# Will this change to a Trainium2 kernel pass its check?

The kernel runs 3 model parts in a row (wan, longf, mobilellm) on the 8 cores of one Trainium2 chip. It is written with Tile and Bass and kept as a source tree under src/, which a build step joins into one file. The check builds it, runs it in the instruction-level simulator with the race detector on, and compares the outputs with a reference. The source before the change passes.

## The change

~~~diff
--- a/src/wan/mod.py
+++ b/src/wan/mod.py
@@ -43,6 +43,8 @@
     nc, sb, vecs = kit.nc, kit.sb, kit.bank16(6)[:, 0:93]
     s.dve.after(s.pe, s.pe.did(nc.tensor.transpose(vecs, sb["vec_rows"][:, :], sb["ident"][0:93, 0:93])))
     s.dve.did(nc.vector.tensor_copy(sb["vecs"][:], vecs))
+    s.dve.after(s.dve)
+    s.dve.did(nc.vector.tensor_scalar(out=sb["vecs"][:, 12:24], in0=sb["vecs"][:, 12:24], scalar1=1.0, scalar2=None, op0=ALU.add))
     s.finish(s.dve, sb["vecs"], kit.ps[3])
     s.finish(s.pe, sb["vec_rows"], sb["ident"])
 def first(kit, s):
@@ -60,11 +62,10 @@
     return gather(kit, [rows(kit, "mod_a")], "R p f -> S (R p) f")
 def apply_first(kit, s, psum):
     nc, sb = kit.nc, kit.sb
-    add_up(kit, s, sb["mod_a_rows"][:, 0, :], psum)
-    s.dve.after(s.pe)
-    s.dve.did(nc.vector.tensor_tensor(out=sb["mod"][:, 0:24], in0=psum, in1=sb["vecs"][:, 0:24], op=ALU.add))
-    s.dve.after(s.dve)
-    return s.dve.did(nc.vector.tensor_scalar(out=sb["mod"][:, 12:24], in0=sb["mod"][:, 12:24], scalar1=1.0, scalar2=None, op0=ALU.add))
+    nc.tensor.matmul(psum, lhsT=sb["mod_a_rows"][:, 0, :], rhs=sb["halves"][:], start=True, stop=False)
+    s.act.after(s.pe, s.pe.did(nc.tensor.matmul(psum, lhsT=sb["ident_f"][:], rhs=sb["vecs"][:, 0:24], start=False, stop=True)))
+    s.finish(s.pe, sb["vecs"])
+    return s.act.did(nc.scalar.activation(sb["mod"][:, 0:24], psum, ACT.Copy))
 def second(kit, s, cols, half):
     partial(kit, s, ["w_mod_b0", "w_mod_b1", "w_mod_b2"], 1, range(12 * half, 12 * half + 12), cols, half == 1)
 def second_out(kit, s, cols, psum):
--- a/src/wan/norm.py
+++ b/src/wan/norm.py
@@ -14,92 +14,88 @@
         s.load("load_d", kit.sb[name], half(kit.sb[name], kit.ins[f"wan_{name}"], pid % 2, 0, 4), engine)
 def tile(kit, i):
     return kit.sb[f"x_half{i // 2}"][:, i % 2, :]
+class Measure:
+    def __init__(self, kit, s):
+        self.kit, self.s, self.roots = kit, s, {}
+        self.st = [kit.sb["ln_stat"][:, 21 * i:21 * i + 21] for i in range(C.TILES)]
+    def look(self, i):
+        for c in range(3):
+            stats(self.s, tile(self.kit, i), self.st[i], c, 3)
+        self.seen = moments(self.s, self.st[i], 3)
+        return self.seen
+    def root(self, i, seen):
+        self.s.act.after(self.s.dve, seen)
+        self.roots[i] = rsqrt(self.s, self.st[i][:, 20:21], self.st[i][:, 19:20], "eps6")
+    def divide(self, i):
+        self.s.dve.after(self.s.act, self.roots[i])
+        normalize(self.s, tile(self.kit, i), tile(self.kit, i), self.st[i][:, 18:19], self.st[i][:, 20:21])
+    def divide_by_act(self, i):
+        nc, (act, dve), mean, rstd = self.kit.nc, (self.s.act, self.s.dve), self.st[i][:, 18:19], self.st[i][:, 20:21]
+        dve.after(act, self.roots[i])
+        act.after(dve, dve.did(nc.vector.tensor_scalar(out=mean, in0=mean, scalar1=rstd, scalar2=-1.0, op0=ALU.mult, op1=ALU.mult)))
+        act.did(nc.scalar.activation(tile(self.kit, i), tile(self.kit, i), ACT.Identity, scale=rstd, bias=mean))
 def measure(kit):
     nc, sb = kit.nc, kit.sb
     with mod.spread_first(kit):
         with section(kit, "wan modulation a, norm") as s:
-            act, dve = s.act, s.dve
-            st = [sb["ln_stat"][:, 21 * i:21 * i + 21] for i in range(C.TILES)]
-            ends = {}
-            def look(i, other=None):
-                for c in range(3):
-                    stats(s, tile(kit, i), st[i], c, 3)
-                    if c == 0 and other is not None:
-                        mean, rstd = st[other][:, 18:19], st[other][:, 20:21]
-                        dve.after(act, ends[other])
-                        act.after(dve, dve.did(nc.vector.tensor_scalar(out=mean, in0=mean, scalar1=rstd, scalar2=-1.0, op0=ALU.mult, op1=ALU.mult)))
-                        act.did(nc.scalar.activation(tile(kit, other), tile(kit, other), ACT.Identity, scale=rstd, bias=mean))
-                moments(s, st[i], 3)
-                act.after(dve)
-                rsqrt(s, st[i][:, 20:21], st[i][:, 19:20], "eps6")
-                ends[i] = act.n
-            def divide(i):
-                dve.after(act, ends[i])
-                normalize(s, tile(kit, i), tile(kit, i), st[i][:, 18:19], st[i][:, 20:21])
+            x = Measure(kit, s)
             mod.condition(kit, s)
             nc.scalar.preload_act_table_set(EXP_SET)
             warm(kit, s, 2, 8)
-            look(0)
-            look(1, 0)
+            x.root(0, x.look(0))
+            seen = x.look(1)
+            x.divide_by_act(0)
+            x.root(1, seen)
             mod.vectors(kit, s)
             mod.first(kit, s)
-            s.sp.after(dve)
+            s.sp.after(s.dve)
             s.prefetch(2)
             load_rope(kit, s, nc.sync, kit.pid_sp)
             s.load("load_b", sb["mem"], [(sb["mem"][:], kit.ins["wan_mem"][:, :])])
             consts.load_pick(kit, s, nc.sync, kit.pid_sp)
-            look(2, 1)
-            s.finish(act, sb["x_half0"])
-            look(3)
-            divide(2)
-            divide(3)
-            s.finish(dve, sb["x_half1"])
-            s.finish(act, sb["ln_stat"], sb["eps6"])
+            x.divide_by_act(1)
+            s.finish(s.dve, sb["ln_stat"])
+            s.finish(s.act, sb["x_half0"], sb["ln_stat"], sb["eps6"])
             s.finish(s.pe, sb["heat"], kit.ps[1])
 class Turned:
     def __init__(self, kit, s):
-        self.kit, self.s, self.turned, self.emptied = kit, s, {}, {}
+        self.kit, self.s, self.turned, self.emptied, self.free = kit, s, {}, {}, {}
     def begin(self):
         kit, s = self.kit, self.s
-        warm(kit, s, 4, 14)
+        warm(kit, s, 4, 8)
         ready = mod.apply_first(kit, s, kit.bank(7)[:, 0:24])
-        s.act.after(s.dve, ready)
-        s.dve.after(s.dve, ready)
-        s.refill(s.dve, ready, "w_cq1")
+        self.free[7] = (s.act, ready)
+        s.refill(s.act, ready, "w_cq1")
+        return ready
+    def bank(self, b, k):
+        return 4 + k % 4 if b else k % 8
     def psum(self, b, k):
-        return self.kit.bank16(4 * b + k % 4)[:, 0:256]
+        return self.kit.bank16(self.bank(b, k))[:, 0:256]
     def turn(self, b, k):
         kit, pe = self.kit, self.s.pe
-        if k >= 4:
-            pe.after(*self.emptied[b, k - 4])
+        if self.bank(b, k) in self.free:
+            pe.after(*self.free[self.bank(b, k)])
         for a in range(2):
             last = kit.nc.tensor.transpose(self.psum(b, k)[:, a * 128:(a + 1) * 128], tile(kit, 2 * b + a)[:, k * 128:(k + 1) * 128], kit.sb["ident"][:])
         self.turned[b, k] = pe.did(last)
-    def modulate(self, b, k):
-        nc, sb, line, p = self.kit.nc, self.kit.sb, self.s.act if (k % 5 in (0, 2) if b else k < 8) else self.s.dve, self.psum(b, k)
+    def modulate(self, b, k, line):
+        nc, sb, p = self.kit.nc, self.kit.sb, self.psum(b, k)
         scale, shift, out = sb["mod"][:, 12 + k:13 + k], sb["mod"][:, k:k + 1], sb[f"h_t{b}"][:, k, :]
         line.after(self.s.pe, self.turned[b, k])
         if line is self.s.dve:
             n = line.did(nc.vector.tensor_scalar(out=out, in0=p, scalar1=scale, scalar2=shift, op0=ALU.mult, op1=ALU.add))
         else:
             n = line.did(nc.scalar.activation(out, p, ACT.Identity, scale=scale, bias=shift))
-        self.emptied[b, k] = (line, n)
-        self.s.touch(line, 4 * b + k % 4)
-    def run(self, b, ahead, step):
-        for k in range(C.KT + ahead):
-            if k < C.KT:
-                self.turn(b, k)
-                step()
-            if k >= ahead:
-                self.modulate(b, k - ahead)
+        self.emptied[b, k] = self.free[self.bank(b, k)] = (line, n)
+        self.s.touch(line, self.bank(b, k))
     def wait(self, b):
         for line in (self.s.act, self.s.dve):
             self.s.pe.after(line, max(n for (tiles, _), (by, n) in self.emptied.items() if tiles == b and by is line))
     def finish(self):
         s, sb = self.s, self.kit.sb
-        s.finish(s.pe, sb["x_half0"], sb["x_half1"], sb["ident"], sb["halves"], sb["mod_a_rows"], sb["heat"])
-        s.finish(s.dve, sb["mod"], sb["vecs"], sb["h_t0"], sb["h_t1"])
-        s.finish(s.act, sb["h_t0"], sb["h_t1"])
+        s.finish(s.pe, sb["x_half0"], sb["x_half1"], sb["ident"], sb["ident_f"], sb["halves"], sb["mod_a_rows"], sb["heat"])
+        s.finish(s.dve, sb["mod"], sb["h_t0"], sb["h_t1"], sb["x_half1"], sb["ln_stat"])
+        s.finish(s.act, sb["mod"], sb["h_t0"], sb["h_t1"], sb["ln_stat"], sb["eps6"])
 def rope_tables(kit, s):
     nc, sb = kit.nc, kit.sb
     for a in range(2):
--- a/src/wan/qkv.py
+++ b/src/wan/qkv.py
@@ -5,6 +5,7 @@
 from src.wan import config as C, memkv, mod, norm
 from src.wan.bias import bias_row
 QUERIES, KEYS = 0, 1
+BY_ACT = 7
 def project(kit, s, name, i, psum, step=lambda k: None):
     w = [s.weights(f"w_{name}{j}") for j in range(2)] if i == 0 else [kit.stream.get(f"w_{name}{j}") for j in range(2)]
     if name != "v":
@@ -53,13 +54,28 @@
     s.finish(s.dve, sb["raw"], sb["rope_a"], sb["rope_b"], sb["rot"], sb[gain], sb["cos2"], sb["sin2"])
 def queries(kit):
     with section(kit, "wan queries") as s:
-        tiles, at, left = norm.Turned(kit, s), [kit.bank(i)[:, 0:C.G] for i in range(C.TILES)], iter(range(C.KT))
+        tiles, x, at, left = norm.Turned(kit, s), norm.Measure(kit, s), [kit.bank(i)[:, 0:C.G] for i in range(C.TILES)], iter(range(C.KT))
+        act, dve = s.act, s.dve
         def turn(k):
             if k % 2 == 0 and (j := next(left, None)) is not None:
                 tiles.turn(1, j)
-                tiles.modulate(1, j)
-        tiles.begin()
-        tiles.run(0, 3, lambda: None)
+                tiles.modulate(1, j, act if j % 5 in (0, 2) else dve)
+        seen = [x.look(i) for i in (2, 3)]
+        ready = tiles.begin()
+        for k in range(8):
+            tiles.turn(0, k)
+        for k in range(BY_ACT):
+            tiles.modulate(0, k, act)
+            if k in (2, 4):
+                x.root(1 + k // 2, seen[k // 2 - 1])
+        for k in range(8, C.KT):
+            tiles.turn(0, k)
+        dve.after(act, ready)
+        for k in range(BY_ACT, C.KT):
+            tiles.modulate(0, k, dve)
+        for i in (2, 3):
+            x.divide(i)
+        s.pe.after(dve)
         for _ in range(2):
             turn(0)
         tiles.wait(0)
~~~

## Review

Nothing has been printed yet beyond the change itself, which moves the layer-norm of x_half1 from the measure section to the queries section and rewrites mod.apply_first. What does src/wan/norm.py hold before the change, from its helpers to Turned?

~~~text
$ cat -n src/wan/norm.py | sed -n '1,80p'
1	from src.common import consts
2	from src.common.base import ACT, ALU, EXP_SET
3	from src.common.lines import section
4	from src.common.norms import moments, normalize, rsqrt, stats
5	from src.common.warm import warm
6	from src.wan import config as C, mod
7	from src.wan.tokens import half
8	def load(kit, s, piece, *queues):
9	    x = kit.sb[f"x_half{piece}"]
10	    for i, (engine, pid) in enumerate(queues):
11	        s.load(f"load_x{piece}", x, half(x, kit.ins["wan_x"], pid % 2, 2 * piece, 2)[i::len(queues)], engine)
12	def load_rope(kit, s, engine, pid):
13	    for name in ("cos", "sin"):
14	        s.load("load_d", kit.sb[name], half(kit.sb[name], kit.ins[f"wan_{name}"], pid % 2, 0, 4), engine)
15	def tile(kit, i):
16	    return kit.sb[f"x_half{i // 2}"][:, i % 2, :]
17	def measure(kit):
18	    nc, sb = kit.nc, kit.sb
19	    with mod.spread_first(kit):
20	        with section(kit, "wan modulation a, norm") as s:
21	            act, dve = s.act, s.dve
22	            st = [sb["ln_stat"][:, 21 * i:21 * i + 21] for i in range(C.TILES)]
23	            ends = {}
24	            def look(i, other=None):
25	                for c in range(3):
26	                    stats(s, tile(kit, i), st[i], c, 3)
27	                    if c == 0 and other is not None:
28	                        mean, rstd = st[other][:, 18:19], st[other][:, 20:21]
29	                        dve.after(act, ends[other])
30	                        act.after(dve, dve.did(nc.vector.tensor_scalar(out=mean, in0=mean, scalar1=rstd, scalar2=-1.0, op0=ALU.mult, op1=ALU.mult)))
31	                        act.did(nc.scalar.activation(tile(kit, other), tile(kit, other), ACT.Identity, scale=rstd, bias=mean))
32	                moments(s, st[i], 3)
33	                act.after(dve)
34	                rsqrt(s, st[i][:, 20:21], st[i][:, 19:20], "eps6")
35	                ends[i] = act.n
36	            def divide(i):
37	                dve.after(act, ends[i])
38	                normalize(s, tile(kit, i), tile(kit, i), st[i][:, 18:19], st[i][:, 20:21])
39	            mod.condition(kit, s)
40	            nc.scalar.preload_act_table_set(EXP_SET)
41	            warm(kit, s, 2, 8)
42	            look(0)
43	            look(1, 0)
44	            mod.vectors(kit, s)
45	            mod.first(kit, s)
46	            s.sp.after(dve)
47	            s.prefetch(2)
48	            load_rope(kit, s, nc.sync, kit.pid_sp)
49	            s.load("load_b", sb["mem"], [(sb["mem"][:], kit.ins["wan_mem"][:, :])])
50	            consts.load_pick(kit, s, nc.sync, kit.pid_sp)
51	            look(2, 1)
52	            s.finish(act, sb["x_half0"])
53	            look(3)
54	            divide(2)
55	            divide(3)
56	            s.finish(dve, sb["x_half1"])
57	            s.finish(act, sb["ln_stat"], sb["eps6"])
58	            s.finish(s.pe, sb["heat"], kit.ps[1])
59	class Turned:
60	    def __init__(self, kit, s):
61	        self.kit, self.s, self.turned, self.emptied = kit, s, {}, {}
62	    def begin(self):
63	        kit, s = self.kit, self.s
64	        warm(kit, s, 4, 14)
65	        ready = mod.apply_first(kit, s, kit.bank(7)[:, 0:24])
66	        s.act.after(s.dve, ready)
67	        s.dve.after(s.dve, ready)
68	        s.refill(s.dve, ready, "w_cq1")
69	    def psum(self, b, k):
70	        return self.kit.bank16(4 * b + k % 4)[:, 0:256]
71	    def turn(self, b, k):
72	        kit, pe = self.kit, self.s.pe
73	        if k >= 4:
74	            pe.after(*self.emptied[b, k - 4])
75	        for a in range(2):
76	            last = kit.nc.tensor.transpose(self.psum(b, k)[:, a * 128:(a + 1) * 128], tile(kit, 2 * b + a)[:, k * 128:(k + 1) * 128], kit.sb["ident"][:])
77	        self.turned[b, k] = pe.did(last)
78	    def modulate(self, b, k):
79	        nc, sb, line, p = self.kit.nc, self.kit.sb, self.s.act if (k % 5 in (0, 2) if b else k < 8) else self.s.dve, self.psum(b, k)
80	        scale, shift, out = sb["mod"][:, 12 + k:13 + k], sb["mod"][:, k:k + 1], sb[f"h_t{b}"][:, k, :]
~~~

Those lines showed the old measure and the first part of Turned; in the change, measure keeps no finish for x_half1 on DVE, and finish(act, ln_stat) remains there while Turned.finish repeats it. What do Line.after, did, finish, refill and touch do in src/common/lines.py?

~~~text
$ cat -n src/common/lines.py | sed -n '1,80p'
1	from contextlib import contextmanager
2	class Line:
3	    def __init__(self, engine, sem):
4	        self.engine, self.sem, self.n = engine, sem, 0
5	    def did(self, inst, by=1):
6	        inst.then_inc(self.sem, by)
7	        self.n += by
8	        return self.n
9	    def after(self, line, n=None):
10	        self.engine.wait_ge(line.sem, line.n if n is None else n)
11	class Section:
12	    def __init__(self, kit):
13	        nc, sem = kit.nc, kit.sems
14	        self.kit, self.done, self.loaded, self.read, self.groups, self.touched, self.recent = kit, {}, {}, {}, {}, {}, []
15	        self.pe, self.dve, self.act = Line(nc.tensor, sem["pe"]), Line(nc.vector, sem["dve"]), Line(nc.scalar, sem["act"])
16	        self.pool, self.sp = Line(nc.gpsimd, sem["pool"]), Line(nc.sync, sem["sp"])
17	    def finish(self, line, *tensors, n=None):
18	        self.done.setdefault((line.sem, line.n if n is None else n), []).extend(t[:] for t in tensors)
19	    def claim(self, line, *tensors):
20	        line.engine.clobber_nop([line.engine.lower_ap(t[:]) for t in tensors])
21	    def touch(self, line, *banks):
22	        for bank in banks:
23	            self.touched[line.sem, bank // 2] = line.n
24	    def load(self, group, tensor, parts, engine=None, reads=()):
25	        engine = engine or self.kit.nc.sync
26	        sem = self.kit.sems[group]
27	        entry = self.groups.setdefault(group, [sem, 0, []])
28	        for dst, src in parts:
29	            engine.dma_start(out=dst, in_=src).then_inc(sem, 16)
30	            entry[1] += 16
31	        entry[2] += [tensor, *reads]
32	    def weights(self, name, line=None):
33	        stream = self.kit.stream
34	        slot = stream.slot(name)
35	        if slot in self.loaded:
36	            (line or self.pe).engine.wait_ge(stream.sems[slot], self.loaded[slot])
37	        return stream.get(name)
38	    def drop(self, name, line=None, n=None, hold=False):
39	        stream, line = self.kit.stream, line or self.pe
40	        self.read[stream.slot(name)] = (line, line.n if n is None else n)
41	        stream.release(name)
42	        if not hold:
43	            self.refill()
44	    def release(self, name):
45	        self.kit.stream.release(name)
46	    def refill(self, line=None, n=None, upto=None, pace=None):
47	        stream = self.kit.stream
48	        if line:
49	            self.sp.after(line, n)
50	        while (slot := stream.free(upto)) is not None:
51	            if slot in self.read:
52	                self.sp.after(*self.read[slot])
53	            if pace and len(self.recent) >= pace:
54	                self.sp.engine.wait_ge(*self.recent[-pace])
55	            self.loaded[slot] = stream.issue(self.loaded.get(slot, 0))
56	            self.recent.append((stream.sems[slot], self.loaded[slot]))
57	    def prefetch(self, count, engine=None):
58	        stream = self.kit.stream
59	        for _ in range(count):
60	            slot = stream.free(None)
61	            self.loaded[slot] = stream.issue(engine=engine)
62	    def keep(self, *names, line=None):
63	        stream, line = self.kit.stream, line or self.pe
64	        for name in names:
65	            self.read[stream.slot(name)] = (line, line.n)
66	    def close(self):
67	        stream = self.kit.stream
68	        for slot, (line, n) in self.read.items():
69	            if slot not in self.loaded:
70	                self.finish(line, stream.slots[slot], n=n)
71	        for (sem, pair), n in self.touched.items():
72	            self.done.setdefault((sem, n), []).append(self.kit.ps[pair][:])
73	        for line in (self.pe, self.dve, self.act, self.pool, self.sp):
74	            if line.n:
75	                self.done.setdefault((line.sem, line.n), [])
76	        for sem, n, tensors in self.groups.values():
77	            self.done.setdefault((sem, n), []).extend(t[:] for t in tensors)
78	        for slot, n in self.loaded.items():
79	            self.done.setdefault((stream.sems[slot], n), []).append(stream.slots[slot][:])
80	@contextmanager
~~~

Lines 5 to 10 of src/common/lines.py showed semaphore counts with did and after, and lines 21 to 23 and 71 to 72 showed that touch records one count per semaphore and pair of banks. What do mod.vectors, first, apply_first, add_up and second_out in src/wan/mod.py read and write?

~~~text
$ cat -n src/wan/mod.py | sed -n '1,80p'
1	from src.common.base import ACT, ALU, BF
2	from src.common.exchange import gather
3	from src.common.lines import section
4	from src.wan import config as C
5	def load_cond(kit, s, engine):
6	    s.load("load_l", kit.sb["cond_row"], [(kit.sb["cond_row"][:], kit.ins["wan_cond"][:, :])], engine)
7	def load_vectors(kit, s, engine):
8	    sb, ins = kit.sb, kit.ins
9	    rows, blocks = sb["vec_rows"], lambda x: x.rearrange("(a b) -> a b", b=128)
10	    s.load("load_a", rows, [
11	        (rows[0:72, :], blocks(ins["wan_b_mod"][:])), (rows[72:89, :], blocks(ins["wan_b_up"][0:2176])),
12	        (rows[89:90, :], blocks(ins["wan_b_up"][2112:2240])), (rows[90:93, :], blocks(ins["wan_b_v"][:])),
13	    ], engine)
14	def partial(kit, s, names, per, blocks, psum, last_of_all=True):
15	    views = [s.weights(n) for n in names]
16	    for b in blocks:
17	        for k in range(3):
18	            w = views[k // per][:, k % per, b * 128:b * 128 + 128]
19	            last = kit.nc.tensor.matmul(psum[:, b:b + 1], lhsT=w, rhs=kit.sb["cond"][:, k:k + 1], start=k == 0, stop=k == 2)
20	    s.pe.did(last)
21	    for n in names if last_of_all else ():
22	        s.drop(n, hold=True)
23	def rows_out(kit, s, cols, psum, rows, psum_out):
24	    nc, parts = kit.nc, rows.shape[1]
25	    s.dve.after(s.pe)
26	    s.dve.did(nc.vector.tensor_copy(cols, psum))
27	    s.pe.after(s.dve)
28	    for i in range(parts):
29	        last = nc.tensor.transpose(psum_out[:, 128 * i:128 * i + 128], cols[:, 12 * i:12 * i + 12], kit.sb["ident_f"][:])
30	    s.dve.after(s.pe, s.pe.did(last))
31	    s.dve.did(nc.vector.tensor_copy(rows, psum_out.rearrange("p (a f) -> p a f", a=parts)))
32	def add_up(kit, s, rows, psum):
33	    return s.pe.did(kit.nc.tensor.matmul(psum, lhsT=rows, rhs=kit.sb["halves"][:], start=True, stop=True))
34	def condition(kit, s):
35	    nc, sb, (pe, act), cond = kit.nc, kit.sb, (s.pe, s.act), kit.bank(7)[:, 0:3]
36	    for k in range(3):
37	        last = nc.tensor.matmul(cond[:, k:k + 1], lhsT=sb["cond_row"][0:1, k * 128:k * 128 + 128], rhs=sb["ones_sq"][0:1, 0:1], start=True, stop=True)
38	    act.after(pe, pe.did(last))
39	    act.did(nc.scalar.activation(sb["cond"][:], cond, ACT.Silu))
40	    s.finish(act, kit.ps[3])
41	    s.finish(pe, sb["cond_row"], sb["ones_sq"])
42	def vectors(kit, s):
43	    nc, sb, vecs = kit.nc, kit.sb, kit.bank16(6)[:, 0:93]
44	    s.dve.after(s.pe, s.pe.did(nc.tensor.transpose(vecs, sb["vec_rows"][:, :], sb["ident"][0:93, 0:93])))
45	    s.dve.did(nc.vector.tensor_copy(sb["vecs"][:], vecs))
46	    s.finish(s.dve, sb["vecs"], kit.ps[3])
47	    s.finish(s.pe, sb["vec_rows"], sb["ident"])
48	def first(kit, s):
49	    sb = kit.sb
50	    cols, rows = kit.bank(5)[:, 0:12], kit.bank(4)[0:12, 0:128]
51	    s.pe.after(s.act, 1)
52	    partial(kit, s, ["w_mod_a0", "w_mod_a1"], 2, range(12), cols)
53	    rows_out(kit, s, sb["mod_a"][:], cols, sb["mod_a_row"][:], rows)
54	    s.finish(s.dve, sb["mod_a"], sb["mod_a_row"], kit.ps[2])
55	    s.finish(s.pe, sb["cond"], sb["ident_f"])
56	def rows(kit, name):
57	    flat = lambda x: x[:].rearrange("p a f -> p (a f)")
58	    return flat(kit.sb[f"{name}_rows"]), flat(kit.sb[f"{name}_row"])
59	def spread_first(kit):
60	    return gather(kit, [rows(kit, "mod_a")], "R p f -> S (R p) f")
61	def apply_first(kit, s, psum):
62	    nc, sb = kit.nc, kit.sb
63	    add_up(kit, s, sb["mod_a_rows"][:, 0, :], psum)
64	    s.dve.after(s.pe)
65	    s.dve.did(nc.vector.tensor_tensor(out=sb["mod"][:, 0:24], in0=psum, in1=sb["vecs"][:, 0:24], op=ALU.add))
66	    s.dve.after(s.dve)
67	    return s.dve.did(nc.vector.tensor_scalar(out=sb["mod"][:, 12:24], in0=sb["mod"][:, 12:24], scalar1=1.0, scalar2=None, op0=ALU.add))
68	def second(kit, s, cols, half):
69	    partial(kit, s, ["w_mod_b0", "w_mod_b1", "w_mod_b2"], 1, range(12 * half, 12 * half + 12), cols, half == 1)
70	def second_out(kit, s, cols, psum):
71	    sb = kit.sb
72	    rows_out(kit, s, sb["mod_b"][:], cols, sb["mod_b_row"][:], psum)
73	    s.finish(s.dve, sb["mod_b"], sb["mod_b_row"], kit.ps[2], kit.ps[3])
74	    s.finish(s.pe, sb["cond"], sb["ident_f"])
75	def sums(kit, s):
76	    nc, sb, psum = kit.nc, kit.sb, kit.bank(6)[:, 0:48]
77	    for i in range(2):
78	        add_up(kit, s, sb["mod_b_rows"][:, i, :], psum[:, 24 * i:24 * i + 24])
79	    s.dve.after(s.pe)
80	    order = lambda x, names: x.rearrange(f"p ({names} b) -> p t i b", t=2, i=2)
~~~

Lines 78 to 80 of src/wan/norm.py were the last seen of Turned; its remaining methods and rope_tables are not yet read. Which lines after 80 use banks or x_half tiles?

~~~text
$ cat -n src/wan/norm.py | sed -n '80,130p'
80	        scale, shift, out = sb["mod"][:, 12 + k:13 + k], sb["mod"][:, k:k + 1], sb[f"h_t{b}"][:, k, :]
81	        line.after(self.s.pe, self.turned[b, k])
82	        if line is self.s.dve:
83	            n = line.did(nc.vector.tensor_scalar(out=out, in0=p, scalar1=scale, scalar2=shift, op0=ALU.mult, op1=ALU.add))
84	        else:
85	            n = line.did(nc.scalar.activation(out, p, ACT.Identity, scale=scale, bias=shift))
86	        self.emptied[b, k] = (line, n)
87	        self.s.touch(line, 4 * b + k % 4)
88	    def run(self, b, ahead, step):
89	        for k in range(C.KT + ahead):
90	            if k < C.KT:
91	                self.turn(b, k)
92	                step()
93	            if k >= ahead:
94	                self.modulate(b, k - ahead)
95	    def wait(self, b):
96	        for line in (self.s.act, self.s.dve):
97	            self.s.pe.after(line, max(n for (tiles, _), (by, n) in self.emptied.items() if tiles == b and by is line))
98	    def finish(self):
99	        s, sb = self.s, self.kit.sb
100	        s.finish(s.pe, sb["x_half0"], sb["x_half1"], sb["ident"], sb["halves"], sb["mod_a_rows"], sb["heat"])
101	        s.finish(s.dve, sb["mod"], sb["vecs"], sb["h_t0"], sb["h_t1"])
102	        s.finish(s.act, sb["h_t0"], sb["h_t1"])
103	def rope_tables(kit, s):
104	    nc, sb = kit.nc, kit.sb
105	    for a in range(2):
106	        s.dve.did(nc.vector.tensor_copy(sb["cos2"][:, :, :, a], sb["cos"][:]))
107	        s.dve.did(nc.vector.tensor_scalar(out=sb["sin2"][:, :, :, a], in0=sb["sin"][:], scalar1=-1.0 if a == 0 else 1.0, scalar2=None, op0=ALU.mult))
108	    s.finish(s.dve, sb["cos"], sb["sin"])
~~~

After the change, measure and queries both use ln_stat, eps6, vecs and ident_f, and queries also uses halves and x_half1; no line has shown the placement of these six. Where in src/ is each of these named, placed or released?

~~~text
$ grep -rnE 'ln_stat|eps6|\bvecs\b|ident_f|halves|x_half|vec_rows|mod_a_rows' src
src/landing.py:5:    ("mod_a_rows",), ("sum_rows",), ("mod_b_rows", "m_r_all"),
src/wan/norm.py:9:    x = kit.sb[f"x_half{piece}"]
src/wan/norm.py:16:    return kit.sb[f"x_half{i // 2}"][:, i % 2, :]
src/wan/norm.py:22:            st = [sb["ln_stat"][:, 21 * i:21 * i + 21] for i in range(C.TILES)]
src/wan/norm.py:34:                rsqrt(s, st[i][:, 20:21], st[i][:, 19:20], "eps6")
src/wan/norm.py:52:            s.finish(act, sb["x_half0"])
src/wan/norm.py:56:            s.finish(dve, sb["x_half1"])
src/wan/norm.py:57:            s.finish(act, sb["ln_stat"], sb["eps6"])
src/wan/norm.py:100:        s.finish(s.pe, sb["x_half0"], sb["x_half1"], sb["ident"], sb["halves"], sb["mod_a_rows"], sb["heat"])
src/wan/norm.py:101:        s.finish(s.dve, sb["mod"], sb["vecs"], sb["h_t0"], sb["h_t1"])
src/wan/query.py:41:    scaled = rsqrt(s, total, total, "eps6", 1.0 / C.D)
src/wan/query.py:53:    s.finish(act, sb["square"], sb["eps6"])
src/wan/cross_output.py:37:            rsqrt(s, st[:, 20:21], st[:, 19:20], "eps6")
src/wan/cross_output.py:59:            s.finish(act, sb["eps6"])
src/wan/plan.py:6:    ("vec_rows", [93, 128], BF, "w_mod", "w_ln"), ("vecs", [128, 93], F32, "w_mod", "w_up"),
src/wan/plan.py:7:    ("mod_a", [128, 12], F32, "w_mod", "w_ln"), ("mod_a_row", [12, 1, 128], F32, "w_mod", "w_q"), ("mod_a_rows", [96, 1, 128], F32, "w_mod", "w_q"),
src/wan/plan.py:17:    *((f"x_half{j}", [128, 2, D], BF, "w_mod", "w_q") for j in range(2)), ("ln_stat", [128, 84], F32, "w_mod", "w_ln"), *((f"h_t{b}", [128, KT, 256], BF, "w_q", "w_qkv") for b in range(2)),
src/wan/mod.py:9:    rows, blocks = sb["vec_rows"], lambda x: x.rearrange("(a b) -> a b", b=128)
src/wan/mod.py:29:        last = nc.tensor.transpose(psum_out[:, 128 * i:128 * i + 128], cols[:, 12 * i:12 * i + 12], kit.sb["ident_f"][:])
src/wan/mod.py:33:    return s.pe.did(kit.nc.tensor.matmul(psum, lhsT=rows, rhs=kit.sb["halves"][:], start=True, stop=True))
src/wan/mod.py:43:    nc, sb, vecs = kit.nc, kit.sb, kit.bank16(6)[:, 0:93]
src/wan/mod.py:44:    s.dve.after(s.pe, s.pe.did(nc.tensor.transpose(vecs, sb["vec_rows"][:, :], sb["ident"][0:93, 0:93])))
src/wan/mod.py:45:    s.dve.did(nc.vector.tensor_copy(sb["vecs"][:], vecs))
src/wan/mod.py:46:    s.finish(s.dve, sb["vecs"], kit.ps[3])
src/wan/mod.py:47:    s.finish(s.pe, sb["vec_rows"], sb["ident"])
src/wan/mod.py:55:    s.finish(s.pe, sb["cond"], sb["ident_f"])
src/wan/mod.py:63:    add_up(kit, s, sb["mod_a_rows"][:, 0, :], psum)
src/wan/mod.py:65:    s.dve.did(nc.vector.tensor_tensor(out=sb["mod"][:, 0:24], in0=psum, in1=sb["vecs"][:, 0:24], op=ALU.add))
src/wan/mod.py:74:    s.finish(s.pe, sb["cond"], sb["ident_f"])
src/wan/mod.py:82:        out=order(sb["mod"][:, 24:72], "t i"), in0=order(psum, "i t"), in1=order(sb["vecs"][:, 24:72], "t i"), op=ALU.add))
src/wan/mod.py:83:    s.finish(s.pe, sb["halves"], sb["mod_b_rows"])
src/wan/mod.py:87:        last = kit.nc.tensor.transpose(kit.bank(7)[0:12, 128 * a:128 * a + 128], kit.sb["mod"][:, at:at + 12], kit.sb["ident_f"][:])
src/wan/mod.py:95:    s.finish(s.pe, sb["mod"], sb["ident_f"])
src/wan/up.py:46:            freed[m] = act.did(nc.scalar.activation(sb["hid"][rows, m, :], kit.bank(m % 8)[rows, 0:256], ACT.Gelu_apprx_tanh, bias=sb["vecs"][rows, 72 + m:73 + m]))
src/wan/up.py:50:        s.finish(act, sb["hid"], sb["vecs"], *kit.ps)
src/wan/attention.py:14:            out=sb[f"mix{h}"][:, 2 * i:2 * i + 2, :], in0=o.rearrange("p (r j) -> p r j", r=2), scalar1=sb["vecs"][:, 90 + h:91 + h], scalar2=None, op0=ALU.add))
src/wan/attention.py:42:            s.finish(s.dve, sb["vecs"])
src/wan/qkv.py:87:            s.dve.after(s.pe, s.pe.did(nc.tensor.transpose(p, sb["ssq"][:], sb["ident_f"][:])))
src/wan/qkv.py:92:            s.finish(s.pe, sb["ssq"], sb["ident_f"], sb["ident"])
src/wan/qkv.py:129:            dve.after(act, rsqrt(s, sb["rstd"][:], psum, "eps6", 1.0 / C.D))
(66 lines in all)
~~~

Hazard one: src/wan/plan.py line 17 gives ln_stat the window from w_mod to w_ln, while the change uses it in the queries section. Hazard two is the bank order. The earlier grep pointed to src/landing.py and src/wan/plan.py but did not show what a window means in time. Where in src/ are the windows w_mod, w_ln and w_q mapped to a phase, an offset or a release?

~~~text
$ grep -rnE 'w_ln|w_mod"|w_q"|PLAN|plan\b|\.retire|\.phase|tile_pool|alloc|\.enter|\.free\(' src
src/wan/config.py:10:    "wan_w_mod": (GROUPED, None), "wan_cond": (None, GROUPED), "wan_mem": ("hbm", None), "wan_w_up": (None, "hbm"), "wan_b_up": ("hbm",), "wan_w_down": ("hbm", None),
src/wan/plan.py:3:STAGES = ["w_mod", "w_ln", "w_q", "w_qkv", "w_attn", "w_mix", "w_o", "w_cq", "w_cross", "w_co", "w_up", "w_down", "w_out"]
src/wan/plan.py:5:    ("cond_row", [1, 384], BF, "w_mod", "w_ln"), ("cond", [128, 3], BF, "w_mod", "w_attn"),
src/wan/plan.py:6:    ("vec_rows", [93, 128], BF, "w_mod", "w_ln"), ("vecs", [128, 93], F32, "w_mod", "w_up"),
src/wan/plan.py:7:    ("mod_a", [128, 12], F32, "w_mod", "w_ln"), ("mod_a_row", [12, 1, 128], F32, "w_mod", "w_q"), ("mod_a_rows", [96, 1, 128], F32, "w_mod", "w_q"),
src/wan/plan.py:10:    ("mod", [128, 72], F32, "w_mod", "w_co"),
src/wan/plan.py:11:    ("mem", [128, D], BF, "w_mod", "w_qkv"), ("mem_t", [128, KT, 128], BF, "w_qkv", "w_qkv"),
src/wan/plan.py:14:    ("brow", [128, D], BF, "w_attn", "w_cq"), ("brow_g", [128, 768], BF, "w_mod", "w_qkv"),
src/wan/plan.py:15:    ("g_q", [128, G], BF, "w_mod", "w_qkv"), ("g_k", [128, G], BF, "w_mod", "w_qkv"), ("g_ck", [128, G], BF, "w_mod", "w_qkv"),
src/wan/plan.py:17:    *((f"x_half{j}", [128, 2, D], BF, "w_mod", "w_q") for j in range(2)), ("ln_stat", [128, 84], F32, "w_mod", "w_ln"), *((f"h_t{b}", [128, KT, 256], BF, "w_q", "w_qkv") for b in range(2)),
src/wan/plan.py:18:    ("cos", [128, TILES, 64], BF, "w_mod", "w_q"), ("sin", [128, TILES, 64], BF, "w_mod", "w_q"),
src/wan/plan.py:19:    ("cos2", [128, TILES, 64, 2], BF, "w_q", "w_qkv"), ("sin2", [128, TILES, 64, 2], BF, "w_q", "w_qkv"),
src/wan/plan.py:20:    ("raw", [128, 2, G], BF, "w_q", "w_qkv"), ("rope_a", [128, 2, G], BF, "w_q", "w_qkv"), ("rope_b", [128, 2, G], BF, "w_q", "w_qkv"),
src/wan/plan.py:21:    ("rot", [128, 2, TILES, G], BF, "w_q", "w_qkv"), ("square", [128, 512], BF, "w_q", "w_cq"),
src/wan/plan.py:22:    ("ssq", [128, 9], F32, "w_q", "w_qkv"), ("sum_row", [9, 128], F32, "w_qkv", "w_qkv"), ("sum_rows", [72, 128], F32, "w_qkv", "w_qkv"),
src/wan/weights.py:10:    w_a, w_b = (ins["wan_w_mod"][:, ds(pid % 2 * n + at, n)] for pid, at, n in ((kit.pid_act, 0, D), (kit.pid_sp, 3072, 2 * D)))
src/mobilellm/weights.py:8:    yield view[:, :, 0:192], rows(ins["mobilellm_w_q"][:, ds(group * 192, 192)])
src/schedule.py:9:from src.longf import attend as l_attend, down as l_down, enter as l_enter, output as l_output, plan as l_plan, up as l_up
src/schedule.py:11:from src.mobilellm import attend as m_attend, down as m_down, enter as m_enter, output as m_output, plan as m_plan
src/schedule.py:13:from src.wan import attention as w_attention, bias as w_bias, cross, cross_output, down, memkv, mod, norm, plan as w_plan, qkv, up
src/schedule.py:16:FIRST, LAST = w_plan.STAGES[0], m_plan.STAGES[-1]
src/schedule.py:91:        rows = [(*r, FIRST, LAST) for r in consts.ROWS] + w_plan.BUFFERS + l_plan.BUFFERS + m_plan.BUFFERS
src/schedule.py:92:        kit.sb = Arena(ctx, nc, rows, landing.GROUPS, w_plan.STAGES + l_plan.STAGES + m_plan.STAGES)
src/schedule.py:94:        kit.sems = {name: tc.alloc_semaphore(name) for name in ("pe", "dve", "act", "pool", "sp", *GROUPS_OF_LOADS)}
src/common/arena.py:8:def plan(rows, stages, base):
src/common/arena.py:40:        region = ctx.enter_context(nc.sbuf_tensor("arena", [128, ARENA_BYTES], U8))
src/common/arena.py:43:            nc.alloc_sbuf_tensor_at(f"ring{i}", [128, SLOT_BYTES // 2], BF, offset=base + i * SLOT_BYTES)
src/common/arena.py:51:                self.of[name] = nc.alloc_sbuf_tensor_at(name, list(shape), dtype, offset=base + at)
src/common/arena.py:54:        for name, (offset, shape, dtype) in plan(list(named.values()), stages, ARENA_BYTES - at).items():
src/common/arena.py:55:            self.of[name] = nc.alloc_sbuf_tensor_at(name, list(shape), dtype, offset=base + at + offset)
src/common/arena.py:56:        self.ps = [ctx.enter_context(nc.psum_tensor(f"ps{i}", [128, 1024], F32)) for i in range(4)]
src/common/lines.py:50:        while (slot := stream.free(upto)) is not None:
src/common/lines.py:60:            slot = stream.free(None)
src/common/stream.py:27:        self.sems = [kit.tc.alloc_semaphore(f"slot{i}") for i in range(RING_SLOTS)]
~~~

src/wan/plan.py lines 3 and 17 put ln_stat in w_mod to w_ln and h_t0, h_t1 in w_q, so the bytes of ln_stat may be reused in w_q; Turned.modulate writes h_t. How does src/common/arena.py place rows with windows, and in what order?

~~~text
$ cat -n src/common/arena.py | sed -n '1,70p'
1	from src.common.base import BF, F32, U8, nbytes
2	ARENA_BYTES = 206 * 1024
3	RING_SLOTS, SLOT_BYTES = 20, 6144
4	PAD = 64
5	FAR = 5
6	def round_up(n):
7	    return (n + PAD - 1) // PAD * PAD
8	def plan(rows, stages, base):
9	    for far in range(FAR, 0, -1):
10	        out = place(rows, stages, base, far)
11	        if not isinstance(out, str):
12	            return out
13	    raise AssertionError(out)
14	def place(rows, stages, base, far):
15	    at = {s: i for i, s in enumerate(stages)}
16	    size_of = lambda r: round_up(nbytes(r[1], r[2]))
17	    life = lambda r: at[r[4]] - at[r[3]] + 1
18	    todo = sorted(rows, key=lambda r: (life(r) < len(stages), -life(r) * size_of(r), r[0]))
19	    placed, out = [], {}
20	    for name, shape, dtype, first, last in todo:
21	        lo, hi, size = at[first], at[last], round_up(nbytes(shape, dtype))
22	        assert lo <= hi and name not in out, name
23	        best = None
24	        for offset in sorted({0, *(o + s for o, s, _, _ in placed), *(o - size for o, _, _, _ in placed)}):
25	            if offset < 0 or offset + size > base:
26	                continue
27	            gap = far
28	            for o, s, a, b in placed:
29	                if o < offset + size and offset < o + s:
30	                    gap = min(gap, a - hi if a > hi else lo - b)
31	            if gap > 0 and (best is None or gap > best[0]):
32	                best = (gap, offset)
33	        if not best:
34	            return f"{name}: no {size} bytes at {first}..{last}"
35	        placed.append((best[1], size, lo, hi))
36	        out[name] = (best[1], shape, dtype)
37	    return out
38	class Arena:
39	    def __init__(self, ctx, nc, rows, groups, stages):
40	        region = ctx.enter_context(nc.sbuf_tensor("arena", [128, ARENA_BYTES], U8))
41	        base = nc.lookup_mloc(region).addr
42	        self.ring = [
43	            nc.alloc_sbuf_tensor_at(f"ring{i}", [128, SLOT_BYTES // 2], BF, offset=base + i * SLOT_BYTES)
44	            for i in range(RING_SLOTS)
45	        ]
46	        at, self.of, named = RING_SLOTS * SLOT_BYTES, {}, {r[0]: r for r in rows}
47	        for group in groups:
48	            size = 0
49	            for name in group:
50	                _, shape, dtype, _, _ = named.pop(name)
51	                self.of[name] = nc.alloc_sbuf_tensor_at(name, list(shape), dtype, offset=base + at)
52	                size = max(size, round_up(nbytes(shape, dtype)))
53	            at += size
54	        for name, (offset, shape, dtype) in plan(list(named.values()), stages, ARENA_BYTES - at).items():
55	            self.of[name] = nc.alloc_sbuf_tensor_at(name, list(shape), dtype, offset=base + at + offset)
56	        self.ps = [ctx.enter_context(nc.psum_tensor(f"ps{i}", [128, 1024], F32)) for i in range(4)]
57	    def __getitem__(self, name):
58	        return self.of[name]
~~~

src/wan/norm.py line 4 imports moments, normalize, rsqrt and stats from src/common/norms.py, and the new Measure uses the value moments returns. What does each of these return, and which waits and columns does each use?

~~~text
$ cat -n src/common/norms.py | sed -n '1,60p'
1	from src.common.base import ACT, ALU
2	def rsqrt(s, out, x, eps, scale=1.0):
3	    act = s.act
4	    act.did(act.engine.activation(out, x, ACT.Ln, bias=s.kit.sb[eps][0:x.shape[0], :], scale=scale))
5	    act.after(act)
6	    return act.did(act.engine.activation(out, out, ACT.Exp, scale=-0.5))
7	def rsqrt_once(s, out, x, eps, scale=1.0):
8	    return s.act.did(s.act.engine.activation(out, x, ACT.Abs_reciprocal_sqrt, bias=s.kit.sb[eps][0:x.shape[0], :], scale=scale))
9	def stats(s, x, st, c, chunks):
10	    n = x.shape[1] // chunks
11	    return s.dve.did(s.dve.engine.bn_stats(out=st[:, 6 * c:6 * c + 6], in_=x[:, c * n:(c + 1) * n]))
12	def moments(s, st, chunks):
13	    s.dve.after(s.dve)
14	    end = 6 * chunks
15	    return s.dve.did(s.dve.engine.bn_aggr(out=st[:, end:end + 2], in_=st[:, 0:end].rearrange("p (c s) -> p c s", s=6)))
16	def normalize(s, out, x, mean, rstd):
17	    return s.dve.did(s.dve.engine.tensor_scalar(out=out, in0=x, scalar1=mean, scalar2=rstd, op0=ALU.subtract, op1=ALU.mult))
~~~

src/common/norms.py line 5 waits ACT on itself between Ln and Exp. In the change, begin drops any wait of ACT between the ACT.Copy into mod and the modulate that reads mod. Which docs lines say whether one engine must wait on its own earlier write?

~~~text
$ grep -rnE 'same engine|same-engine|own (write|semaphore)|in order|pipelin|in-order|program order' docs
(library or docs, not printed)
~~~

The grep pointed to docs/trainium-docs/engines/02-vector-engine.md lines 313 to 325, where the gap after a DVE op is no fence that makes its data visible to the next op. Line 325 was cut off in the grep; the case there, a [P,1] statistic used as the next op's scalar, is the shape of mod[:, k] in modulate. What does the rest of that line say of the value read and of other engines?

~~~text
$ cat -n docs/trainium-docs/engines/02-vector-engine.md | sed -n '323,328p'
(library or docs, not printed)
~~~

Line 325 of 02-vector-engine.md answers with a measurement on trn2 under relaxed ordering, the default there: where one DVE op followed another directly and no semaphore stood between them, a [P,1] statistic from tensor_reduce was stale as the second op's scalar, and likewise on ScalarE from accum_out to scale. A semaphore, one DVE op in between or forced strict ordering removes it; in raw Bass the semaphore has to be written in the kernel. Still open: the bytes under ln_stat. Does the changed kernel race on mod?

## Verdict

1. The change moves normalization of x_half1 into queries and lets ACT, not DVE, write mod[:, 0:24] in mod.apply_first.
2. Before, DVE wrote mod, and norm.py lines 66 and 67 made ACT and DVE wait for that count (ready) before modulate read mod as scale and shift (lines 80 to 85).
3. Now DVE still waits (dve.after(act, ready)), SP waits in refill, and PE waits at turn(0, 7) through free[7]. ACT has no wait on ready before modulate 0.
4. ACT modulates k = 0 to 6 and waits for turned[0, k]. PE issues those seven turns before it waits for ready at k = 7, so these counts do not prove the copy complete. lines.py lines 5 to 10 add no other wait.
5. 02-vector-engine.md line 325 reports, for the default relaxed ordering mode on trn2, that the next DVE op read a [P,1] tensor_reduce statistic stale as its scalar where no semaphore stood between, and the same on ScalarE from accum_out to scale; it leaves that semaphore to the kernel in raw Bass. norms.py line 5 has such a wait. This weighs most: a data race on mod.
6. Banks: turns 8 to 11 wait through free for modulate 0 to 3; turns of b = 1 wait for the last modulate of banks 4 to 7. Closed.
7. vecs: mod.py line 82 reads columns 24 to 72, up.py and attention.py from 72 on, so the added 1.0 reaches just apply_first. Closed.
8. ln_stat ends at w_ln in plan.py line 17 but is used in w_q; its offset was not worked out. Open, likely the same class.

Forecast: data race.

## The check

~~~text
tile_stack_wan_longf_mobilellm.py: 49 modules, 2656 lines
E   concourse.bass_interp.WorkerRaceCondition: Worker process crashed during simulation: 1 (exit code 1), 2 (exit code 1), 3 (exit code 1), 4 (exit code 1), 5 (exit code 1), 6 (exit code 1), 7 (exit code 1), 8 (exit code 1)
E   Worker 1 raised bass_rust.RaceCondition: Single-core race (core 0)
E   READ(timed_kernel/mod_214) without proper synchronization with prior op WRITE(timed_kernel/mod_214) which is Activation instruction #20, but this READ is only synchronized with Activation instructions through #19.
E   Prior Instruction I-523 : ACT Activation wait:S[dve]>=19 out=[dt.float32@timed_kernel/mod_214_set:[[72, 128], [1, 24]]] in=[dt.float32@ps3_set+512:[[1024, 128], [1, 24]], 0, 1, 0] func=ActivationFunctionType.Copy  update:S[act]++1 layer=timed_kernel
E   Current Instruction I-573 : ACT Activation wait:S[pe]>=2 out=[dt.bfloat16@timed_kernel/h_t0_166_set:[[3072, 128], [1, 256]]] in=[dt.bfloat16@ps0_set:[[2048, 128], [1, 256]], dt.float32@timed_kernel/mod_214_set:[[72, 128], [1, 1]], dt.float32@timed_kernel/mod_214_set+12:[[72, 128], [1, 1]], 0] func=ActivationFunctionType.Identity  update:S[act]++1 layer=timed_kernel
E   Prior WRITE AP: PhysicalAccessPattern(ap=[[72, 128], [1, 24]], offset=0, dtype=dt.float32, dynamic_ap_info=None, memref='timed_kernel/mod_214', memsetref='timed_kernel/mod_214_set', shape_register=None, bass_ap=None)
E   Current READ AP: PhysicalAccessPattern(ap=[[72, 128], [1, 1]], offset=0, dtype=dt.float32, dynamic_ap_info=None, memref='timed_kernel/mod_214', memsetref='timed_kernel/mod_214_set', shape_register=None, bass_ap=None)
E   Shadow view of prior WRITE:183
E   Shadow view of current READ:195
E   Prior Instruction Traceback:
E     File "test_sim_stack_wan_longf_mobilellm.py", line 1161, in test_tile_stack_wan_longf_mobilellm
E       _rtest()
E     File "test_sim_stack_wan_longf_mobilellm.py", line 867, in test_tile_stack_wan_longf_mobilellm
E       _ret = tile_stack_wan_longf_mobilellm_kernel(tc, ins, outs)
E     File "src/main.py:7, in tile_stack_wan_longf_mobilellm_kernel
E       schedule__run(tc, ins, outs)
E     File "src/schedule.py:99, in schedule__run
E       schedule__wan_layer(kit, y0)
E     File "src/schedule.py:38, in schedule__wan_layer
E       wan_qkv__queries(kit)
E     File "src/wan/qkv.py:64, in wan_qkv__queries
E       ready = tiles.begin()
E     File "src/wan/norm.py:66, in begin
E       ready = wan_mod__apply_first(kit, s, kit.bank(7)[:, 0:24])
E     File "src/wan/mod.py:68, in wan_mod__apply_first
E       return s.act.did(nc.scalar.activation(sb["mod"][:, 0:24], psum, common_base__ACT.Copy))
E   Current Instruction Traceback:
E     File "test_sim_stack_wan_longf_mobilellm.py", line 1161, in test_tile_stack_wan_longf_mobilellm
E       _rtest()
E     File "test_sim_stack_wan_longf_mobilellm.py", line 867, in test_tile_stack_wan_longf_mobilellm
E       _ret = tile_stack_wan_longf_mobilellm_kernel(tc, ins, outs)
E     File "src/main.py:7, in tile_stack_wan_longf_mobilellm_kernel
E       schedule__run(tc, ins, outs)
E     File "src/schedule.py:99, in schedule__run
E       schedule__wan_layer(kit, y0)
E     File "src/schedule.py:38, in schedule__wan_layer
E       wan_qkv__queries(kit)
E     File "src/wan/qkv.py:68, in wan_qkv__queries
E       tiles.modulate(0, k, act)
E     File "src/wan/norm.py:88, in modulate
E       n = line.did(nc.scalar.activation(out, p, common_base__ACT.Identity, scale=scale, bias=shift))
E   caused by RuntimeError: in instruction I-573: OpDebugInfo(OpDebugInfoData { op_name: None, tensorizer_id: None, filename: Some("tile_stack_wan_longf_mobilellm.py"), lineno: Some(2298), bass_funcname: Some("wan_norm__Turned.modulate"), kernel_name: Some("test_tile_stack_wan_longf_mobilellm:timed_kernel"), 
E   (The other workers' errors are in this exception's `raised`, and on stderr.)
1 failed
~~~

## Finding the cause

The output names ACT instruction 20, the copy into mod, and the modulate read at src/wan/norm.py line 88 knowing ACT through 19. Which line in the changed src/wan/norm.py follows apply_first in begin, and is it unique?

~~~text
$ grep -rnE 'ready|self\.free\[' src/wan/norm.py
66:        ready = mod.apply_first(kit, s, kit.bank(7)[:, 0:24])
67:        self.free[7] = (s.act, ready)
68:        s.refill(s.act, ready, "w_cq1")
69:        return ready
77:            pe.after(*self.free[self.bank(b, k)])
89:        self.emptied[b, k] = self.free[self.bank(b, k)] = (line, n)
~~~

The grep answered that lines 66 to 69 of src/wan/norm.py form begin from the copy on, and line 67 occurs once there. The patch adds an ACT self-wait on ready between lines 66 and 67. Does the check still report a read of mod that is not ordered with its write?

The message names a race on mod: activation I-523 in apply_first (src/wan/mod.py line 68) writes mod[:, 0:24] as ACT instruction 20, and activation I-573 in Turned.modulate (src/wan/norm.py line 88) reads mod as scale and bias, knowing ACT through 19. Modulate 0 waits for turned[0, 0], and PE waits for ready at turn(0, 7), after that turn. The change moved the write from DVE to ACT and dropped the two waits of begin, s.act.after(s.dve, ready) and s.dve.after(s.dve, ready). DVE got a new wait on ready in queries; ACT got none, and in the message the order of the ACT queue does not count as synchronization of that read with the write.

~~~diff
--- a/src/wan/norm.py
+++ b/src/wan/norm.py
@@ -64,6 +64,7 @@
         kit, s = self.kit, self.s
         warm(kit, s, 4, 8)
         ready = mod.apply_first(kit, s, kit.bank(7)[:, 0:24])
+        s.act.after(s.act, ready)
         self.free[7] = (s.act, ready)
         s.refill(s.act, ready, "w_cq1")
         return ready
~~~

The check likely passes: ACT waits for its own copy before modulate 0, and PE and DVE keep their waits on ready. What could still fail is ln_stat, whose window ends at w_ln while queries uses it; its bytes were not worked out.

~~~text
tile_stack_wan_longf_mobilellm.py: 49 modules, 2657 lines
E   concourse.bass_interp.WorkerRaceCondition: Worker process crashed during simulation: 3 (exit code 1), 4 (exit code 1), 5 (exit code 1), 6 (exit code 1), 7 (exit code 1), 8 (exit code 1)
E   Worker 3 raised bass_rust.RaceCondition: Single-core race (core 2)
E   WRITE(timed_kernel/h_t0_166) without proper synchronization with prior op READ(timed_kernel/ln_stat_280) which is DVE instruction #26, but this WRITE is only synchronized with DVE instructions through #22.
E   Prior Instruction I-506 : DVE BNStatsAggregate wait:S[dve]>=25 out=[dt.float32@timed_kernel/ln_stat_280_set+60:[[84, 128], [1, 2]]] in=[dt.float32@timed_kernel/ln_stat_280_set+42:[[84, 128], [1, 18]]]  update:S[dve]++1 layer=timed_kernel
E   Current Instruction I-576 : ACT Activation wait:S[pe]>=7 out=[dt.bfloat16@timed_kernel/h_t0_166_set+256:[[3072, 128], [1, 256]]] in=[dt.bfloat16@ps0_set+1024:[[2048, 128], [1, 256]], dt.float32@timed_kernel/mod_214_set+1:[[72, 128], [1, 1]], dt.float32@timed_kernel/mod_214_set+13:[[72, 128], [1, 1]], 0] func=ActivationFunctionType.Identity  update:S[act]++1 layer=timed_kernel
E   Prior READ AP: PhysicalAccessPattern(ap=[[84, 128], [1, 18]], offset=42, dtype=dt.float32, dynamic_ap_info=None, memref='timed_kernel/ln_stat_280', memsetref='timed_kernel/ln_stat_280_set', shape_register=None, bass_ap=None)
E   Current WRITE AP: PhysicalAccessPattern(ap=[[3072, 128], [1, 256]], offset=256, dtype=dt.bfloat16, dynamic_ap_info=None, memref='timed_kernel/h_t0_166', memsetref='timed_kernel/h_t0_166_set', shape_register=None, bass_ap=None)
E   Shadow view of prior READ:148
E   Shadow view of current WRITE:209
E   Prior Instruction Traceback:
E     File "test_sim_stack_wan_longf_mobilellm.py", line 1161, in test_tile_stack_wan_longf_mobilellm
E       _rtest()
E     File "test_sim_stack_wan_longf_mobilellm.py", line 867, in test_tile_stack_wan_longf_mobilellm
E       _ret = tile_stack_wan_longf_mobilellm_kernel(tc, ins, outs)
E     File "src/main.py:7, in tile_stack_wan_longf_mobilellm_kernel
E       schedule__run(tc, ins, outs)
E     File "src/schedule.py:99, in schedule__run
E       schedule__wan_layer(kit, y0)
E     File "src/schedule.py:38, in schedule__wan_layer
E       wan_qkv__queries(kit)
E     File "src/wan/qkv.py:63, in wan_qkv__queries
E       seen = [x.look(i) for i in (2, 3)]
E     File "src/wan/norm.py:24, in look
E       self.seen = common_norms__moments(self.s, self.st[i], 3)
E     File "src/common/norms.py:15, in common_norms__moments
E       return s.dve.did(s.dve.engine.bn_aggr(out=st[:, end:end + 2], in_=st[:, 0:end].rearrange("p (c s) -> p c s", s=6)))
E   Current Instruction Traceback:
E     File "test_sim_stack_wan_longf_mobilellm.py", line 1161, in test_tile_stack_wan_longf_mobilellm
E       _rtest()
E     File "test_sim_stack_wan_longf_mobilellm.py", line 867, in test_tile_stack_wan_longf_mobilellm
E       _ret = tile_stack_wan_longf_mobilellm_kernel(tc, ins, outs)
E     File "src/main.py:7, in tile_stack_wan_longf_mobilellm_kernel
E       schedule__run(tc, ins, outs)
E     File "src/schedule.py:99, in schedule__run
E       schedule__wan_layer(kit, y0)
E     File "src/schedule.py:38, in schedule__wan_layer
E       wan_qkv__queries(kit)
E     File "src/wan/qkv.py:68, in wan_qkv__queries
E       tiles.modulate(0, k, act)
E     File "src/wan/norm.py:89, in modulate
E       n = line.did(nc.scalar.activation(out, p, common_base__ACT.Identity, scale=scale, bias=shift))
E   caused by RuntimeError: in instruction I-576: OpDebugInfo(OpDebugInfoData { op_name: None, tensorizer_id: None, filename: Some("tile_stack_wan_longf_mobilellm.py"), lineno: Some(2299), bass_funcname: Some("wan_norm__Turned.modulate"), kernel_name: Some("test_tile_stack_wan_longf_mobilellm:timed_kernel"), 
E   (The other workers' errors are in this exception's `raised`, and on stderr.)
1 failed
~~~

The printed error is no longer the read of mod: worker 3 raises on a write of h_t0 against a read of ln_stat, on shared bytes. The patch lengthens the window of ln_stat in src/wan/plan.py line 17 to w_q. Does place find bytes for it, and does the check then pass?

The message names a write of h_t0 by ACT modulate I-576 (src/wan/norm.py line 89), not ordered with DVE instruction 26, I-506, the bn_aggr of moments that reads ln_stat (src/common/norms.py line 15) in queries: the two tiles share bytes. src/wan/plan.py line 17 ends ln_stat at w_ln and starts h_t0 at w_q, and place in src/common/arena.py lines 28 to 35 lets rows with disjoint windows overlap. The change moved look, root and divide of tiles 2 and 3 into queries, which also writes h_t0, without lengthening that window. Before, ln_stat was last used in measure. For a section with done=, 02-tile.md line 169 leaves the order among the instructions within its body to the kernel, by waits and drains.

~~~diff
--- a/src/wan/plan.py
+++ b/src/wan/plan.py
@@ -14,7 +14,7 @@
     ("brow", [128, D], BF, "w_attn", "w_cq"), ("brow_g", [128, 768], BF, "w_mod", "w_qkv"),
     ("g_q", [128, G], BF, "w_mod", "w_qkv"), ("g_k", [128, G], BF, "w_mod", "w_qkv"), ("g_ck", [128, G], BF, "w_mod", "w_qkv"),
     ("g_cq", [128, D], BF, "w_attn", "w_cq"),
-    *((f"x_half{j}", [128, 2, D], BF, "w_mod", "w_q") for j in range(2)), ("ln_stat", [128, 84], F32, "w_mod", "w_ln"), *((f"h_t{b}", [128, KT, 256], BF, "w_q", "w_qkv") for b in range(2)),
+    *((f"x_half{j}", [128, 2, D], BF, "w_mod", "w_q") for j in range(2)), ("ln_stat", [128, 84], F32, "w_mod", "w_q"), *((f"h_t{b}", [128, KT, 256], BF, "w_q", "w_qkv") for b in range(2)),
     ("cos", [128, TILES, 64], BF, "w_mod", "w_q"), ("sin", [128, TILES, 64], BF, "w_mod", "w_q"),
     ("cos2", [128, TILES, 64, 2], BF, "w_q", "w_qkv"), ("sin2", [128, TILES, 64, 2], BF, "w_q", "w_qkv"),
     ("raw", [128, 2, G], BF, "w_q", "w_qkv"), ("rope_a", [128, 2, G], BF, "w_q", "w_qkv"), ("rope_b", [128, 2, G], BF, "w_q", "w_qkv"),
~~~

The check likely passes: place keeps ln_stat, with 384 bytes per partition, apart from h_t0 and h_t1 and the other rows of w_q, and the ACT self-wait on ready stays. A lack of room or a shifted placement elsewhere would show otherwise.

~~~text
tile_stack_wan_longf_mobilellm.py: 49 modules, 2657 lines
Relative error of output 0 in the simulator: 2.553e-03
Relative error of output 1 in the simulator: 5.174e-03
Relative error of output 2 in the simulator: 6.191e-03
1 passed
~~~

The fix was run again with one part left out at a time (lines of the changed kernel):
- src/wan/norm.py:67: needed; without it: E   concourse.bass_interp.WorkerRaceCondition: Worker process crashed during simulation: 1 (exit code 1), 2 (exit code 1), 4 (exit code 1), 5 (exit code 1), 6 (exit code 1), 8 (exit code 1)
- src/wan/plan.py:17: needed; without it: E   concourse.bass_interp.WorkerRaceCondition: Worker process crashed during simulation: 3 (exit code 1), 4 (exit code 1), 5 (exit code 1), 7 (exit code 1)

## Why

ACT now copies into mod in apply_first, and begin lost ACT's wait on ready; the first modulate read mod synchronized with ACT through instruction 19, while the copy was 20. With a wait of ACT on ready added, the printed race was ACT's write of h_t0 against DVE's read of ln_stat in queries: src/wan/plan.py ended the window of ln_stat at w_ln, which let the two share bytes. Extending it to w_q as well passed; without either part a WorkerRaceCondition returned, its tiles not printed.

The first try's forecast of a likely pass left the bytes of ln_stat not worked out; h_t0 shared them.

In these runs, an ACT read of mod without a wait for its write failed, as did unordered uses of ln_stat and h_t0 on shared bytes in queries; a wait for mod's write, with the window of ln_stat including w_q, held.

Read before the verdict: src/wan/norm.py:1-80, src/common/lines.py:1-80, src/wan/mod.py:1-80, src/wan/norm.py:80-130, src/common/arena.py:1-70, src/common/norms.py:1-60, docs/trainium-docs/engines/02-vector-engine.md:323-328.
